# Will this change to a Trainium2 kernel pass its check?

The kernel runs 3 model parts in a row (gemma, jetmoe, whisper) on the 8 cores of one Trainium2 chip. It is written with Tile and Bass and kept as a source tree under src/, which a build step joins into one file. The check builds it, runs it in the instruction-level simulator with the race detector on, and compares the outputs with a reference. The source before the change passes.

## The change

~~~diff
--- a/src/common/exchange.py
+++ b/src/common/exchange.py
@@ -2,7 +2,7 @@
 from concourse.kernels.custom_comms import collective
 from src.common.base import ALL, ALU
 from src.common.peers import Peers
-RING = 51
+RING = 55
 EVERY_ENGINE = 16
 class Net:
     def __init__(self, tc):
@@ -87,6 +87,21 @@
         self._close()
         if not wait:
             self.at_root.append((arrived, own))
+    def debug_mark(self, dst, src):
+        slots = [self.arrivals.pop(0) for _ in range(8)]
+        for arm, rank in self.peers.arms():
+            to, mask = self.peers.reach(arm, 0)
+            self.cc.remote_dma_fused([self._transfer(to, mask, [(dst(rank), src)], slots[rank])])
+        self._close()
+        self.marks = getattr(self, "marks", []) + [slots]
+    def debug_wait(self, dst, n):
+        marks, self.marks = self.marks[:n], self.marks[n:]
+        for arm, rank in self.peers.arms():
+            if not rank:
+                for slots in marks:
+                    for r in range(8):
+                        to, mask = self.peers.reach(self.peers.by_logical[arm.logical + r], 0)
+                        self.cc.wait_inc(slots[r], mask.bit_count(), acquire=[dst])
     def _wait_at_root(self, arrived, own, mask, buffers):
         increments = self.peers.root_increments + own * mask.bit_count()
         self.cc.wait_inc(arrived, increments, acquire=list(buffers))
--- a/src/gemma/order.py
+++ b/src/gemma/order.py
@@ -1,5 +1,5 @@
 from src.common.arena import Space
-from src.common.base import F32, N_CORES, P
+from src.common.base import BF16, F32, N_CORES, P
 from src.common.exchange import Exchange
 from src.common.handover import Handed
 from src.common.matmul import keep_warm, make_zeros
@@ -118,6 +118,13 @@
     k.free("wo")
     load_down(k, [("wo", 8)])
     send_hidden(k, 0, 0, 0)
+    k.dbg = k.program.arena.place("dbg", [1, 6, 8, 2], BF16, 212288)
+    k.dbg_src = k.program.arena.place("dbg_src", [1, 16], BF16, 212288 + 256)
+    k.nc.vector.memset(k.dbg_src[:], 0.0)
+    k.program.ex_dbg = k.ex_dbg = Exchange(k.net, [k.dbg[:]], sends=16, lanes=0, stream="dbg")
+    k.program.dbg_mark = lambda m: k.ex_dbg.debug_mark(lambda r: k.dbg[:, m, r, :], k.dbg_src[:, 0:2])
+    k.program.dbg_wait = lambda n: k.ex_dbg.debug_wait(k.dbg[:], n)
+    k.program.dbg_mark(0)
     send_hidden(k, 0, 1, 1)
     play((u[3], 1), s[2], u[2])
     send_hidden(k, 0, 2, 2)
--- a/src/jetmoe/order.py
+++ b/src/jetmoe/order.py
@@ -96,6 +96,8 @@
     keep_own_rows(k)
     gate_section(k, p)
     sent = shared_gather_send(k)
+    k.program.dbg_wait(1)
+    k.program.dbg_mark(3)
     load_window_starts(k)
     up_start_section(k, p)
     for arrival in sent:
--- a/src/whisper/order.py
+++ b/src/whisper/order.py
@@ -45,6 +45,7 @@
     out()
     qkv_bias(k)
     load_qkv(k, after=keep_warm(k, 5, 7))
+    k.program.dbg_wait(1)
     k.ex = Exchange(k.net, [tile[:] for tile in k.remote], sends=20, lanes=1, tally=True)
     yield
     k.ex.everyone(k.hello[:], k.second[:], repeat="R p q -> S (R p) q")
~~~

## Review

The diff adds debug_mark and debug_wait in src/common/exchange.py, which src/gemma/order.py calls on an Exchange, and raises RING from 51 to 55. This read of that file asks how arrival semaphores are made and popped, and what _close and _transfer do.

~~~text
$ cat -n src/common/exchange.py | sed -n '1,80p'
1	import concourse.bass as bass
2	from concourse.kernels.custom_comms import collective
3	from src.common.base import ALL, ALU
4	from src.common.peers import Peers
5	RING = 51
6	EVERY_ENGINE = 16
7	class Net:
8	    def __init__(self, tc):
9	        self.tc, self.nc, self.peers, self.opened = tc, tc.nc, Peers(tc), 0
10	    def block(self, buffers, slots, stream):
11	        n = slots if self.opened else RING
12	        self.opened += 1
13	        return self.tc.collective(replica_groups=ALL, shared_outs=list(buffers), sems=n, stream=stream)
14	class Exchange:
15	    def __init__(self, net, buffers, sends, lanes, stream=None, tally=False):
16	        self.tc, self.nc, self.peers = net.tc, net.nc, net.peers
17	        self.block = net.block(buffers, sends + lanes, stream)
18	        self.cc = self.block.__enter__()
19	        slots = list(self.cc.sems)[-(sends + lanes) :]
20	        self.arrivals, self.lanes, self.tally = slots[:sends], slots[sends:], tally
21	        self.unread = []
22	        self.to_root = []
23	        self.at_root = []
24	    def _lane(self, wanted=True):
25	        if not wanted:
26	            return None
27	        lane = self.lanes.pop(0)
28	        self.lanes.append(lane)
29	        while not self.tally and any(u[0] is lane for u in self.unread):
30	            self._settle_oldest()
31	        return lane
32	    def _close(self):
33	        if self.block is not None:
34	            self.block.__exit__(None, None, None)
35	            self.block = None
36	    def _sent(self, lane, count, sources):
37	        self._close()
38	        if lane is not None:
39	            self.unread.append((lane, count, sources))
40	    @property
41	    def last_send(self):
42	        return self.cc.last_trigger
43	    def everyone(self, dst, src, announce=True, lane=True, **pattern):
44	        arrived, lane = self.arrivals.pop(0), self._lane(lane)
45	        how = {} if lane is None else {"local_sem": lane}
46	        inc = self.cc.remote_dma_broadcast_einops(dst, src, remote_sem=arrived, **how, **pattern)
47	        self._sent(lane, self.nc.gpsimd.remote_dma_broadcast_local_sem_inc, [src])
48	        if announce:
49	            self.announce((arrived, inc, [dst]))
50	        return arrived, inc, [dst]
51	    def scatter(self, dst, src, pattern, **how):
52	        return self.everyone(dst, src, rearrange=pattern, **how)
53	    def gather(self, dst, src):
54	        free = " ".join("abcd"[: len(src.shape) - 1])
55	        return self.everyone(dst, src, repeat=f"R p {free} -> S p R {free}")
56	    def announce(self, arrival):
57	        sem, inc, buffers = arrival
58	        self.cc.wait_inc(sem, inc, acquire=buffers)
59	    def _transfer(self, to, mask, pieces, arrived):
60	        pieces = [([src], [bass.Dst(dst, rid=to.rid, pnc=to.pnc, write_sem=arrived.sem)]) for dst, src in pieces]
61	        return bass.RemoteDMATransfer(dma_engine_mask=mask, pieces=pieces, alu_op=bass.HOSTGEN_ALU_COPY)
62	    def pair(self, moves):
63	        arrived, lane = self.arrivals.pop(0), self._lane()
64	        share = EVERY_ENGINE // len(moves(0))
65	        for arm, rank in self.peers.arms():
66	            transfers = []
67	            for n, (flip, pieces) in enumerate(moves(rank % 2)):
68	                to, mask = self.peers.reach(arm, rank ^ flip)
69	                mine = sum(1 << e for e in range(n * share, (n + 1) * share))
70	                assert mask & mine == mine, (arm.logical, mask)
71	                transfers.append(self._transfer(to, mine, pieces, arrived))
72	            self.cc.remote_dma_fused(transfers, local_sem=lane)
73	        every = [piece for parity in range(2) for _, pieces in moves(parity) for piece in pieces]
74	        self._sent(lane, EVERY_ENGINE, [src for _, src in every])
75	        self.announce((arrived, EVERY_ENGINE, [dst for dst, _ in every]))
76	    def root(self, pieces, buffers, lane=True, own=False, wait=True):
77	        arrived, lane = self.arrivals.pop(0), self._lane(lane)
78	        if lane is not None:
79	            self.to_root.append((lane, [src for _, src in pieces(0)]))
80	        for arm, rank in self.peers.arms():
~~~

Lines 10-23 show that the first block gets RING semaphores and later blocks get sends + lanes, that arrivals are the head of the last slots, and that _close at 32-35 exits the block once. The hazards to weigh so far are bytes shared by dbg at 212288, the semaphore count, and the block order. From the diff hunk at gemma/order.py 118, this read asks what lives around that point.

~~~text
$ cat -n src/gemma/order.py | sed -n '84,150p'
84	    share(k, 1, "y")
85	    run(o[2])
86	    keep_warm(k, 5, 5)
87	    residual(k, 0)
88	    run(o[3], 1)
89	    share(k, 2, "y")
90	    mlp_input(k, 0)
91	    run(o[3])
92	    residual(k, 1)
93	    share(k, 3, "y")
94	    keep_warm(k, 6, 5)
95	    share(k, 0, "x")
96	    mlp_input(k, 1)
97	    load_gate_up(k, 1, k.last_x1T)
98	    keep_warm(k, 4, 5)
99	    residual(k, 2)
100	    share(k, 1, "x")
101	def first_group(k):
102	    k.free("hid0", "hid1", "hid2", "hid3")
103	    k.hid = {(t, g): k.tile(f"hid{t}", f"hid{t}{g}", [P, N_CORES, 3, P]) for t in range(NT) for g in range(NG)}
104	    s = [mlp_scale(k, t) for t in range(NT)]
105	    u = [gate_up(k, 0, t, t) for t in range(NT)]
106	    run(u[0], 1)
107	    share(k, 2, "x")
108	    mlp_input(k, 2)
109	    run(u[0], 1)
110	    residual(k, 3)
111	    play((u[0], 1), (s[0], 1))
112	    share(k, 3, "x")
113	    mlp_input(k, 3)
114	    play((u[1], 1), s[0], u[0], (u[1], 1), (s[1], 1), (u[1], 1), s[1], u[1], (u[2], 3), (s[2], 1))
115	    k.ex.settle()
116	    k.ex_hid = Exchange(k.net, [tile[:] for tile in k.hid.values()], sends=12, lanes=5, stream="hid")
117	    load_gate_up(k, 2, None)
118	    k.free("wo")
119	    load_down(k, [("wo", 8)])
120	    send_hidden(k, 0, 0, 0)
121	    send_hidden(k, 0, 1, 1)
122	    play((u[3], 1), s[2], u[2])
123	    send_hidden(k, 0, 2, 2)
124	    play((u[3], 1), (s[3], 1), (u[3], 1), s[3], u[3])
125	    send_hidden(k, 0, 3, 3)
126	    k.free("w0")
127	    load_down(k, [("w0", 21)])
128	def other_groups(k):
129	    for n in range(NT, NG * NT):
130	        g, t = divmod(n, NT)
131	        if n >= len(k.hid_mine):
132	            k.ex_hid.release(k.hid_mine[n % len(k.hid_mine)])
133	        gate_up_pipeline(k, g, t, n)
134	        send_hidden(k, g, t, n)
135	        if n == 7:
136	            k.free("w1")
137	            load_down(k, [("w1", 7)])
138	            yield
139	def output(k, first):
140	    k.free("w2", "wr")
141	    k.y_mine = [k.tile("w2", f"y_mine{t}", [P, COLS]) for t in range(NT - 1)]
142	    k.row["z"] = k.tile("w2", "row_z", [P, P], F32)
143	    k.y_all = [k.tile("w2", f"y{t}", [P, N_CORES, COLS], at=GEMMA_Y[0] - GEMMA["w2"][0] + t * 2 * D) for t in range(NT)]
144	    k.zg = [k.tile("wr", f"zg{t}", [P, COLS], F32) for t in range(NT - 1)] + [k.tile("wr", "zg3", [P, COLS])]
145	    k.zg_all = k.tile("wr", "zg_all", [P, N_CORES, COLS])
146	    k.rows["z"] = k.tile("wr", "rows_z", [P, P], F32)
147	    k.ex_out = Exchange(k.net, [tile[:] for tile in (*k.y_all, k.rows["z"], k.zg_all)], sends=9, lanes=9, stream="out")
148	    products = [down(k, t) for t in range(NT)]
149	    k.hidden_sent = next(products[0])
150	    run(products[1], 1)
~~~

The same read of src/common/exchange.py leaves the placement of dbg open: the diff puts it at byte 212288 with arena.place. This search asks where arena.place and the arena's limits are defined, which offsets near 212288 occur in src/, and which blocks are opened with Exchange.

~~~text
$ grep -rnE 'def place|class Arena|21[0-9]{4}|20[4-9][0-9]{3}|Exchange\(|ARENA|TOP =|LIMIT|212 \*|208 \*' src
src/jetmoe/order.py:77:    k.ex = Exchange(k.net, remote, sends=3 + len(BATCHES) + 2, lanes=len(BATCHES) + 1)
src/jetmoe/order.py:127:    k.ex_root = Exchange(k.net, [k.y[:]], sends=len(BATCHES) * TB, lanes=len(BATCHES), stream="root")
src/jetmoe/plan.py:11:def place_tiles(k):
src/whisper/order.py:48:    k.ex = Exchange(k.net, [tile[:] for tile in k.remote], sends=20, lanes=1, tally=True)
src/gemma/order.py:28:    k.ex = Exchange(k.net, [tile[:] for tile in early], sends=24, lanes=6, stream="early")
src/gemma/order.py:116:    k.ex_hid = Exchange(k.net, [tile[:] for tile in k.hid.values()], sends=12, lanes=5, stream="hid")
src/gemma/order.py:147:    k.ex_out = Exchange(k.net, [tile[:] for tile in (*k.y_all, k.rows["z"], k.zg_all)], sends=9, lanes=9, stream="out")
src/gemma/plan.py:4:def place_tiles(k):
src/common/arena.py:2:SBUF_BYTES = 212992
src/common/arena.py:12:class Arena:
src/common/arena.py:15:    def place(self, name, shape, dtype, at):
src/common/plan.py:2:CONST = (210688, 2304)
src/common/plan.py:30:    "next": (208128, 2560),
src/common/plan.py:41:    "x": (208128, 2560),
src/build.py:181:    def place(name):
~~~

The search showed SBUF_BYTES 212992 in src/common/arena.py line 2 and CONST at 210688 with size 2304 in src/common/plan.py line 2, so the range 210688 to 212992 contains 212288. This read asks what else is laid in that range by the plan.

~~~text
$ cat -n src/common/plan.py | sed -n '1,60p'
1	from src.common.arena import check_apart
2	CONST = (210688, 2304)
3	GEMMA = {
4	    "h2": (0, 18432),
5	    "hid0": (18432, 18432),
6	    "hid1": (36864, 18432),
7	    "hid2": (55296, 18432),
8	    "hid3": (73728, 18432),
9	    "wo": (92160, 9216),
10	    "wr": (101376, 9216),
11	    "w0": (110592, 24576),
12	    "w1": (135168, 24576),
13	    "w2": (159744, 24576),
14	    "keep": (184320, 26368),
15	}
16	GEMMA_Y = (162176, 18432)
17	JETMOE = {
18	    "ring": (0, 90112),
19	    "hs_all": (90112, 11264),
20	    "mine2": (105472, 1024),
21	    "mine0": (159744, 1536),
22	    "xT": (110592, 16384),
23	    "recv": (126976, 8192),
24	    "rows": (135168, 8064),
25	    "ws": (143232, 11264),
26	    "early": (154496, 5248),
27	    "x": (162176, 18432),
28	    "late": (180608, 3712),
29	    "keep": (184320, 23808),
30	    "next": (208128, 2560),
31	}
32	DENSE = {"w": (110592, 24576), "hid": (143232, 11264), "x": (188416, 19712)}
33	WHISPER = {
34	    "remote": (0, 32768),
35	    "first": (32768, 57344),
36	    "memT": (90112, 15360),
37	    "late": (106496, 28672),
38	    "early": (135168, 8064),
39	    "wide": (143232, 15744),
40	    "work": (180608, 27520),
41	    "x": (208128, 2560),
42	}
43	GEMMA_BANKS = {
44	    "xT": (0, 1, 6), "rot": 7, "k": 2, "v": 3, "q": (4, 5),
45	    "scores": 6, "turned": 1, "mix": 7,
46	    "gain": (2, 3), "y": (2, 3), "row_y": 1, "row_x": 1, "sum_y": 0, "sum_x": 6, "x1T": 0, "r2": 6,
47	    "w_gate": (4, 2), "w_up": (5, 3),
48	    "w_gate_piped": (0, 2, 4), "w_up_piped": (1, 3, 5),
49	    "y2": (6, 5), "row_z": (0, 0, 0, 1), "sum_z": (7, 2, 7, 0),
50	}
51	DOWN_BANKS = ((0, 3), (3, 3), (6, 3), (9, 3), (12, 2), (14, 2))
52	CUT_BANKS = ({"vector": 0, "scalar": 1}, {"vector": 2, "scalar": 3}, {"vector": 4}, {"scalar": 5})
53	TURN_BANKS = ((6, 7), (6, 7), (0, 1), (4, 5))
54	SUM_BANKS = ({"vector": 2, "scalar": 3}, {"vector": 6, "scalar": 7}, {"vector": 0}, {"scalar": 1})
55	WHISPER_BANKS = {
56	    "b_qkv": 2, "columns": 5,
57	    "x_own": 3, "hT": (7, 5), "qk": 6, "v": 7, "qk_turned": 5, "qkc_turned": 7,
58	    "self_scores": (6, 5, 7), "self_P": 6, "self_mix": 5,
59	    "project": (5, 6), "gram": 7,
60	    "memT": (0, 1),
~~~

The same search named src/common/arena.py lines 2, 12 and 15, but did not show how tiles placed over one another are ordered. This read asks whether place checks overlap and what type of tile it returns.

~~~text
$ cat -n src/common/arena.py | sed -n '1,60p'
1	from src.common.base import BF16, BYTES, F32, product
2	SBUF_BYTES = 212992
3	N_BANKS = 8
4	BANK_BYTES = 2048
5	def rounded(n, to=32):
6	    return (n + to - 1) // to * to
7	def overlap(a, b):
8	    return a[0] < b[0] + b[1] and b[0] < a[0] + a[1]
9	def check_apart(one, other):
10	    shared = [(a, b) for a in one for b in other if overlap(a, b)]
11	    assert not shared, shared
12	class Arena:
13	    def __init__(self, sbuf, psum):
14	        self.sbuf, self.psum, self.count = sbuf, psum, 0
15	    def place(self, name, shape, dtype, at):
16	        size = product(shape[1:]) * BYTES[dtype]
17	        assert 0 <= at and at + size <= SBUF_BYTES and at % 32 == 0, (name, at, size)
18	        return self.sbuf.tile(list(shape), dtype, name=name, offset=at)
19	    def bank(self, name, shape, dtype, bank):
20	        size = product(shape[1:]) * BYTES[dtype]
21	        assert bank * BANK_BYTES + size <= N_BANKS * BANK_BYTES, (name, bank, size)
22	        self.count += 1
23	        return self.psum.tile(list(shape), dtype, name=f"{name}_{self.count}", offset=bank * BANK_BYTES)
24	class Space:
25	    def __init__(self, arena, layer, regions, banks):
26	        self.arena, self.layer, self.regions, self.banks = arena, layer, regions, banks
27	        ranges = sorted(regions.values())
28	        for n, one in enumerate(ranges):
29	            check_apart([one], ranges[n + 1 :])
30	        assert sum(ranges[-1]) <= SBUF_BYTES, (layer, ranges[-1])
31	        self.used = dict.fromkeys(regions, 0)
32	    def tile(self, region, name, shape, dtype=BF16, at=None):
33	        first, size = self.regions[region]
34	        need = rounded(product(shape[1:]) * BYTES[dtype])
35	        if at is None:
36	            at = self.used[region]
37	            self.used[region] += need
38	        assert at + need <= size, (self.layer, region, name, at, need, size)
39	        return self.arena.place(f"{self.layer}_{name}", shape, dtype, first + at)
40	    def lay(self, owner, region, dtype=BF16, **shapes):
41	        for name, shape in shapes.items():
42	            if isinstance(shape, tuple):
43	                tiles = [self.tile(region, f"{name}{i}", shape[1], dtype) for i in range(shape[0])]
44	            else:
45	                tiles = self.tile(region, name, shape, dtype)
46	            setattr(owner, name, tiles)
47	    def free(self, *regions):
48	        for region in regions:
49	            self.used[region] = 0
50	    def bank(self, role, shape, dtype=F32, turn=0):
51	        banks = role if isinstance(role, int) else self.banks[role]
52	        if not isinstance(banks, int):
53	            banks = banks[turn % len(banks)]
54	        return self.arena.bank(f"{self.layer}_{role}", shape, dtype, banks)
~~~

The same search placed CONST in src/common/plan.py but did not show its users. This search asks where CONST or the arena's place is used across src/.

~~~text
$ grep -rnE 'CONST|\.place\(|arena|"const"|'"'"'const'"'"'|ones|ident' src
src/jetmoe/dispatch.py:22:        k.nc, [place[:, j, :] for j in range(ND // 2)], [blocks[:, j, :] for j in range(ND // 2)], k.const.ident
src/jetmoe/down.py:60:        turn(nc, [tb[:, ts(a, P)] for a in range(n)], blocks, k.const.ident, raises=(p, [p.turned[g]]))
src/jetmoe/down.py:71:    done[p.rows[N_GROUPS - 1], 2] += [k.yw, k.const.ident, k.hid, *k.ps]
src/jetmoe/owners.py:69:    turn(nc, [wt[:, ts(u, OWN)] for u in range(2)], blocks, k.const.ident)
src/jetmoe/fallback.py:3:from src.common.arena import Space
src/jetmoe/fallback.py:35:        tile = Space(k.program.arena, "dense", DENSE, {}).tile
src/jetmoe/fallback.py:64:        turn(nc, [turned], [s.h[:].rearrange("p (q j) -> p j q", j=ND)[:, j, :]], k.const.ident)
src/jetmoe/shared.py:35:    last = turn(nc, turned, [hs[:, 0:FSA], hs[:, FSA:FSL]], k.const.ident)
src/jetmoe/order.py:1:from src.common.arena import Space
src/jetmoe/order.py:27:        super().__init__(program, "jetmoe", Space(program.arena, "jetmoe", JETMOE, {}))
src/jetmoe/routed.py:69:    used = [k.hsT, k.hs_last, k.sg_last, k.rstd, k.const.ident, *k.ring.slots, k.sg, k.hT, k.gT, k.slot_rstd, *k.ps]
src/whisper/cross_attn.py:37:    turn(nc, [pp[:, n, :] for n in range(6)], [k.P[j][:, ts(6 * g + n, 128)] for n in range(6)], k.const.ident)
src/whisper/cross_attn.py:63:    nc.tensor.matmul(so[:, T : T + TC], lhsT=k.const.ones[:120, :], rhs=k.c_RC[:], start=True, stop=True)
src/whisper/cross_kv.py:25:            k.last = turn(nc, [pt[:, a, :] for a in range(5)], blocks, k.const.ident)
src/whisper/mlp.py:20:    turn(nc, [pt[:, m, :] for m in range(2)], [k.x2f[:, m, :] for m in range(2)], k.const.ident32)
src/whisper/mlp.py:31:    bc_ps, ident = [], k.const.ident[:T, :T]
src/whisper/mlp.py:33:        scaled(nc, engine, dg[:, c, 0, :], ident, col)
src/whisper/mlp.py:34:        return lambda: diagonal_rest(nc, dg[:, c, 1, :], ident, col, dg[:, c, 0, :])
src/whisper/mlp.py:36:        bc_ps.append(spread_diagonals(k, "ln3", [dg[:, c, n, :] for n in range(2)], k.const.ones[:T, :]))
src/whisper/order.py:2:from src.common.arena import Space
src/whisper/order.py:28:        super().__init__(program, "whisper", Space(program.arena, "whisper", WHISPER, WHISPER_BANKS))
src/whisper/project.py:9:    turn(k.nc, [pt[:, m, :] for m in range(2)], [k.x[:, own_columns(k, m)] for m in range(2)], k.const.ident)
src/whisper/vectors.py:24:            out=k.every16[:], in_=k.const.ident[:].rearrange("p (r s) -> p s r", s=16), axis=AX.X, op=ALU.add
src/whisper/vectors.py:52:        nc.tensor.matmul(ps[:, a, :], lhsT=rows[:, a::NK], rhs=k.const.ident[:n, :n], start=True, stop=True)
src/whisper/vectors.py:61:        one = k.const.ones[0:1, 0:1]
src/whisper/vectors.py:74:                ps[:, m, 0:4], lhsT=k.rowsB[:, own_columns(k, m)], rhs=k.const.ident[:4, :4], start=True, stop=True
src/whisper/vectors.py:76:            nc.tensor.matmul(ps[:, m, 4:7], lhsT=k.rowsO[:, m::2], rhs=k.const.ident[:3, :3], start=True, stop=True)
src/whisper/self_attn.py:26:        turn(nc, [ps[:, n, :] for n in range(len(tiles))], [k.xn[:, a::NK] for a in tiles], k.const.ident)
src/whisper/self_attn.py:55:        turn(k.nc, [ptc[0:32, n, :], ptc[32:64, n, :]], blocks, k.const.ident)
src/whisper/self_attn.py:68:    accumulate(k.nc, s, [(k.const.ident[:T, :T], k.mask[:]), (q, kk)])
src/whisper/cross_query.py:15:        nc.vector.tensor_copy(k.row_of[:, n, :], k.const.ident[0:2, n : n + 1].broadcast_to([2, T]))
src/whisper/cross_query.py:47:    turn(nc, [pt[:]], [k.cq[:, bass.ds(k.o_at, 128)]], k.const.ident)
src/whisper/cross_query.py:52:    picked = k.const.ident[:T, bass.ds(k.t_at, TC)]
src/gemma/norm.py:23:    return rsqrt_of_shares(k, k.rows[n][eight, :], k.const.ones32[eight, 0:1], r, EPS, f"sum_{n}", turn=t)
src/gemma/order.py:1:from src.common.arena import Space
src/gemma/order.py:23:        super().__init__(program, "gemma", Space(program.arena, "gemma", GEMMA, GEMMA_BANKS))
src/gemma/order.py:31:    k.const.make_ones()
src/gemma/order.py:36:    k.const.make_identity()
src/gemma/order.py:40:    k.const.make_identity32()
src/gemma/qkv.py:7:    k.nc.scalar.activation(out=k.junk[:, 0:1], in_=k.const.ones32[:, 0:1], func=ACTF.Exp)
(90 lines in all)
~~~

The plan showed CONST spans bytes 210688 to 212992 and WHISPER x ends at 210688; place in src/common/arena.py lines 15 to 18 checks the size and alignment only. Which tiles fill CONST, and in which sizes, those results did not show. This search asks for the code that makes these tiles and where program holds them.

~~~text
$ grep -rnE 'CONST\b|def make_|class Const|\.place\(|Arena\(|ones32 ?=|ident32 ?=|zeros ?=|class Program|"const"|make_zeros|k\.const ?=|self\.const' src
src/jetmoe/route.py:7:def make_constants(k):
src/jetmoe/order.py:5:from src.common.matmul import make_zeros
src/jetmoe/order.py:36:    make_zeros(k, "late")
src/whisper/order.py:5:from src.common.matmul import keep_warm, make_zeros
src/whisper/order.py:40:    make_zeros(k, "first")
src/gemma/norm.py:5:def make_gain(k, name, raw, shape):
src/gemma/norm.py:9:def make_row_gain(k, name, i):
src/gemma/order.py:5:from src.common.matmul import keep_warm, make_zeros
src/gemma/order.py:34:    make_zeros(k, "w2")
src/gemma/attention.py:7:def make_mask(k):
src/common/arena.py:39:        return self.arena.place(f"{self.layer}_{name}", shape, dtype, first + at)
src/common/constants.py:2:from src.common.plan import CONST
src/common/constants.py:24:class Constants:
src/common/constants.py:26:        self.nc, self.arena, self.at, self.built = tc.nc, arena, CONST[0], set()
src/common/constants.py:28:        self.ident32 = self._place("ident32", [P, P], F32)
src/common/constants.py:30:        self.ones32 = self._place("ones32", [P, P], F32)
src/common/constants.py:34:        assert self.at <= sum(CONST)
src/common/constants.py:35:        return self.arena.place(f"const_{name}", shape, dtype, at)
src/common/constants.py:40:    def make_ones(self):
src/common/constants.py:44:    def make_identity(self):
src/common/constants.py:49:    def make_identity32(self):
src/common/plan.py:2:CONST = (210688, 2304)
src/common/matmul.py:38:def make_zeros(k, region, columns=512):
src/common/matmul.py:39:    k.zeros = k.tile(region, "zeros", [P, columns])
src/common/program.py:6:class Program:
src/common/program.py:9:        self.arena = Arena(sbuf, psum)
src/common/program.py:10:        self.const = Constants(tc, self.arena)
src/common/program.py:25:        self.const, self.stream, self.net = program.const, program.stream, program.net
~~~

The read of src/gemma/order.py lines 84 to 150 showed settle at 115 and the hid block at 116, but not what is laid by place_tiles in src/gemma/plan.py, named at line 4 by the earlier search. This read asks whether gemma tiles use the constant range.

~~~text
$ cat -n src/gemma/plan.py | sed -n '1,60p'
1	from functools import partial
2	from src.common.base import F32, N_CORES, P, ts
3	from src.gemma.config import COLS, D, FC, HD, KD, NT, T
4	def place_tiles(k):
5	    lay = partial(k.space.lay, k)
6	    lay("hid0", x=(NT, [P, D]))
7	    lay("hid1", xT=(2, [P, KD, 256]))
8	    lay("hid2", wq=[P, KD, HD], wk=[P, KD, P], wv=[P, KD, P])
9	    lay("hid3", mixT=(NT, [P, N_CORES, 2, P]))
10	    lay("wo", wo=[P, 16, COLS])
11	    lay("h2", h_main=(NT, [P, 16, P]), h_rest=(NT, [P, 2, P]))
12	    lay("w1", rot_raw=[P, 2, NT, P], g2_raw=[1, 2, COLS], cs=[P, 3, T], rot=[P, 2, NT, P])
13	    lay("w1", k_raw=(2, [P, 2, 256]), kT=(2, [P, 2, 256]), v=(2, [P, 2, 2, P]))
14	    lay("w1", tmp_k=(2, [P, 2, 256]), tmp_q=(2, [P, 2, P]), q_raw=(2, [P, 2, P]))
15	    lay("w2", k_mine=(2, [P, 256]), v_mine=(2, [P, 2, P]), qT=(NT, [P, 2, P]), mix=(NT, [P, 2, P]))
16	    lay("w2", F32, tanh=(2, [P, 384]), yg=(NT, [P, COLS]))
17	    lay("w2", p=(2, [P, 384]), pT=(2, [P, 384]), junk_x=[P, D])
18	    lay("keep", ga_raw=[P, KD], xs=[P, NT, COLS], gm_raw=[P, 2], gr_raw=[16, 2], junk=[P, COLS], x1=[P, NT, COLS])
19	    lay("keep", F32, sx=[P, NT], sx_eps=[P, NT], ra=[P, NT], r2=[P, NT, P], diag=[P, P], gate=[P, 3, P])
20	    lay("keep", F32, st=(2, [P, 8]), shares=(NT, [P, 8]), r=(NT, [P, 8]))
21	    lay("keep", x1T=(NT, [P, 2, P]), x1rT=(NT, [16, 2, P]), gelu=(2, [P, 3, P]), up=(2, [P, 3, P]))
22	    lay("keep", hid_mine=(5, [P, 3, P]))
23	    k.row = {n: k.tile("keep", f"row_{n}", [P, P], F32) for n in "yx"}
24	    k.rows = {n: k.tile("keep", f"rows_{n}", [P, P], F32) for n in "yx"}
25	    k.w_rest = {name: k.tile("wr", f"{name}_rest", [P, 2, FC]) for name in ("w_gate", "w_up")}
26	    for name in ("w_gate", "w_up"):
27	        gate_up_columns(k, name, 0)
28	def gate_up_columns(k, name, g):
29	    w = k.w_all[name, g] = k.tile(f"w{g}", f"{name}{g}", [P, 16, 384])
30	    k.w_main[name, g] = [w[:, :, ts(j, P)] for j in range(3)]
31	    return w
~~~

The search answers who fills CONST: Constants in src/common/constants.py, starting at CONST[0] by line 26 and bounded by line 34; its full tile list was not shown. The plan for gemma lays tiles by named region and does not name CONST. This read asks for each constant tile's size, hence its last byte against 212288.

~~~text
$ cat -n src/common/constants.py | sed -n '1,60p'
1	from src.common.base import ALU, BF16, F32, P
2	from src.common.plan import CONST
3	MASKED = -(2.0**100)
4	def select(pool, ap, keep, fill, base, row, column):
5	    steps = (column,) if isinstance(column, int) else column
6	    pattern = [[step, n] for step, n in zip(steps, ap.shape[1:])]
7	    return pool.affine_select(
8	        out=ap, in_=ap, pattern=pattern, compare_op=keep, fill=fill, base=base, channel_multiplier=row
9	    )
10	def diagonal(pool, ap, shift=0):
11	    return select(pool, ap, ALU.not_equal, 1.0, -shift, 1, -1)
12	def less_than(pool, ap, column):
13	    pool.memset(ap, 1.0)
14	    return select(pool, ap, ALU.is_ge, 0.0, -1, -1, column)
15	def identity(pool, ap):
16	    pool.memset(ap, 0.0)
17	    return diagonal(pool, ap)
18	def up_to_diagonal(pool, ap):
19	    pool.memset(ap, 0.0)
20	    return select(pool, ap, ALU.is_ge, MASKED, 0, 1, -1)
21	def beyond_diagonal(pool, ap):
22	    pool.memset(ap, 0.0)
23	    return select(pool, ap, ALU.is_ge, MASKED, -1, -1, 1)
24	class Constants:
25	    def __init__(self, tc, arena):
26	        self.nc, self.arena, self.at, self.built = tc.nc, arena, CONST[0], set()
27	        self.ident = self._place("ident", [P, P], BF16)
28	        self.ident32 = self._place("ident32", [P, P], F32)
29	        self.ones = self._place("ones", [P, P], BF16)
30	        self.ones32 = self._place("ones32", [P, P], F32)
31	        self.minus_half = self._place("minus_half", [P, 1], F32)
32	    def _place(self, name, shape, dtype):
33	        at, self.at = self.at, self.at + max(32, shape[1] * (2 if dtype == BF16 else 4))
34	        assert self.at <= sum(CONST)
35	        return self.arena.place(f"const_{name}", shape, dtype, at)
36	    def _first(self, name):
37	        new = name not in self.built
38	        self.built.add(name)
39	        return new
40	    def make_ones(self):
41	        if self._first("ones"):
42	            self.nc.vector.memset(self.ones32[:], 1.0)
43	            self.nc.vector.memset(self.ones[:], 1.0)
44	    def make_identity(self):
45	        if self._first("ident"):
46	            pool = self.nc.gpsimd
47	            identity(pool, self.ident[:])
48	            pool.memset(self.minus_half[:], -0.5)
49	    def make_identity32(self):
50	        if self._first("ident32"):
51	            self.nc.vector.tensor_copy(self.ident32[:], self.ident[:])
~~~

The read of src/gemma/plan.py left open how the added block interacts with the semaphores and the queue. From the call tc.collective in src/common/exchange.py line 13, this search asks where the library defines collective and its stream and sems rules.

~~~text
$ grep -rnE 'def |class |assert |raise |release_stream|stream' lib/concourse/kernels/custom_comms.py
grep: lib/concourse/kernels/custom_comms.py: No such file or directory
~~~

Line 31 of src/common/constants.py ends the constants at 210688 + 256 + 512 + 256 + 512 + 32 = 212256, before dbg at 212288; dbg needs 6*8*2*2 = 192 bytes and dbg_src starts at 212544, so no shared bytes were found. The named library path did not exist, so the semaphore question stays open. This search asks where lib/ defines collective's semaphore ring and its reuse rule.

~~~text
$ grep -rnE 'def collective\(|class .*Collective|_sem_ring|sem_ring|sems: int|sems\[|def wait_inc|def remote_dma_fused|sems=|ring_pos|next_sem|streams?\[' lib/concourse
(library or docs, not printed)
~~~

The search pointed to lib/concourse/bass.py lines 1727 to 1797, where lists of semaphores are returned as sems[:count] and a stream is named at 1768, but it did not show the reuse rule itself. This read asks which rule decides the semaphores of a later block with another stream, and so whether RING at 55 keeps live counts apart.

~~~text
$ cat -n lib/concourse/bass.py | sed -n '1722,1800p'
(library or docs, not printed)
~~~

The lines of lib/concourse/bass.py showed lists of semaphores kept by key but not the reuse rule between streams, so the question about RING at 55 is not answered. The memory hazard is closed by lines read; the semaphore hazard and the queue order stay open.

## Verdict

1. The change adds a dbg tile, a dbg_src tile, a further block, of stream dbg, with 16 arrival slots, two rounds of small sends to rank 0 and two waits there; RING goes from 51 to 55.
2. Memory, closed: src/common/constants.py lines 26 to 33 end the constants at 210688 + 256 + 512 + 256 + 512 + 32 = 212256. The dbg tile takes 212288 to 212480 (6*8*2*2 = 192 bytes), and dbg_src takes 212544 to 212576. The regions in src/common/plan.py for GEMMA, JETMOE, DENSE and WHISPER end at or below 210688, and SBUF_BYTES is 212992. Both offsets are multiples of 32, as src/common/arena.py line 17 requires.
3. Data order, partly open: the memset precedes the send in program order, and the diff shows no later write to dbg_src. Round 3 writes dbg[:, 3], while the wait for round 0 acquires the whole dbg tile; the lines that decide this were not read.
4. Semaphores, open and heaviest: src/common/exchange.py lines 11 to 20 give the first block RING slots and have dbg ask for 16. Round 0's 8 dbg slots stay pending through the out block until the wait in jetmoe, and round 3's 8 from there until the wait in whisper. The reuse rule was not read; RING 55 likely keeps live slots apart.
5. Order, open: the waits come well after the sends in program order and concern rank 0, so a cycle is unlikely. The result is likely a pass.

Forecast: passes.

## The check

~~~text
tile_stack_gemma_jetmoe_whisper.py: 50 modules, 3129 lines
Relative error of output 0 in the simulator: 7.891e-03
Relative error of output 1 in the simulator: 8.938e-03
Relative error of output 2 in the simulator: 1.003e-02
1 passed
~~~

## What the pass rests on

The check answered the open question: the changed kernel passes, with relative errors near 1e-2 or less. The offset 212288 keeps dbg past the last constant, minus_half, which ends at 212256. This search asks how src/ creates the sbuf pool and where minus_half and ones32 are read, to see what an overlap would meet.

~~~text
$ grep -rnE 'minus_half|ones32|tile_pool|_pool\(|sbuf ?=|as sbuf|sbuf,|release|dbg' src
src/main.py:10:    with tc.sbuf_pool(name="sbuf", bufs=1) as sbuf, tc.psum_pool(name="psum", bufs=1) as psum:
src/main.py:11:        run_layers(Program(tc, ins, outs, list(SPECS), sbuf, psum))
src/jetmoe/order.py:99:    k.program.dbg_wait(1)
src/jetmoe/order.py:100:    k.program.dbg_mark(3)
src/whisper/order.py:48:    k.program.dbg_wait(1)
src/gemma/norm.py:23:    return rsqrt_of_shares(k, k.rows[n][eight, :], k.const.ones32[eight, 0:1], r, EPS, f"sum_{n}", turn=t)
src/gemma/order.py:121:    k.dbg = k.program.arena.place("dbg", [1, 6, 8, 2], BF16, 212288)
src/gemma/order.py:122:    k.dbg_src = k.program.arena.place("dbg_src", [1, 16], BF16, 212288 + 256)
src/gemma/order.py:123:    k.nc.vector.memset(k.dbg_src[:], 0.0)
src/gemma/order.py:124:    k.program.ex_dbg = k.ex_dbg = Exchange(k.net, [k.dbg[:]], sends=16, lanes=0, stream="dbg")
src/gemma/order.py:125:    k.program.dbg_mark = lambda m: k.ex_dbg.debug_mark(lambda r: k.dbg[:, m, r, :], k.dbg_src[:, 0:2])
src/gemma/order.py:126:    k.program.dbg_wait = lambda n: k.ex_dbg.debug_wait(k.dbg[:], n)
src/gemma/order.py:127:    k.program.dbg_mark(0)
src/gemma/order.py:139:            k.ex_hid.release(k.hid_mine[n % len(k.hid_mine)])
src/gemma/order.py:171:            k.ex_out.release(k.x1)
src/gemma/qkv.py:7:    k.nc.scalar.activation(out=k.junk[:, 0:1], in_=k.const.ones32[:, 0:1], func=ACTF.Exp)
src/gemma/oproj.py:32:    ps = spread_diagonals(k, "r2", [k.diag[:]], k.const.ones32[:])
src/common/arena.py:13:    def __init__(self, sbuf, psum):
src/common/arena.py:14:        self.sbuf, self.psum, self.count = sbuf, psum, 0
src/common/constants.py:30:        self.ones32 = self._place("ones32", [P, P], F32)
src/common/constants.py:31:        self.minus_half = self._place("minus_half", [P, 1], F32)
src/common/constants.py:42:            self.nc.vector.memset(self.ones32[:], 1.0)
src/common/constants.py:48:            pool.memset(self.minus_half[:], -0.5)
src/common/exchange.py:122:    def release(self, tile):
src/common/program.py:7:    def __init__(self, tc, ins, outs, order, sbuf, psum):
src/common/program.py:9:        self.arena = Arena(sbuf, psum)
src/common/norms.py:7:    exponent = const.minus_half[0 : x.shape[0]]
~~~

The earlier read of src/common/arena.py line 18 showed sbuf.tile called with offset, but not what Tile does when a tile is placed over a live one. This search asks where the library documents offset and the overlap of tiles.

~~~text
$ grep -rnE 'overlap.*(tile|offset)|offset=.*tile|potentially conflicting|waiting for tile slot|explicit offset' lib/concourse/tile.py
(nothing)
~~~

The search showed the exponent taken from minus_half at src/common/norms.py line 7 and one pool for SBUF at src/main.py line 10; no line of lib/concourse/tile.py matched the pattern searched. This search asks in docs/ how a tile placed over a live one waits.

~~~text
$ grep -rnE 'offset=|overlapping tile|overlaps|waiting for.*release|released|after (its|the) release' docs
(library or docs, not printed)
~~~

The same search showed the exponent taken from minus_half in src/common/norms.py at line 7, but not the instruction that reads it. This read asks which engine reads it.

~~~text
$ cat -n src/common/norms.py | sed -n '1,40p'
1	from src.common.base import ACTF, ALU, AX, P
2	from src.common.evacuate import copy
3	from src.common.matmul import accumulate
4	def square_sum(nc, junk, values, total, scale=1.0):
5	    return nc.scalar.activation(out=junk, in_=values, func=ACTF.Square, scale=scale, accum_out=total)
6	def rsqrt_by_power(nc, out, x, const):
7	    exponent = const.minus_half[0 : x.shape[0]]
8	    if x.shape[1] > 1:
9	        exponent = exponent.to_broadcast(list(x.shape))
10	    return nc.gpsimd.tensor_tensor(out=out, in0=x, in1=exponent, op=ALU.pow)
11	def rsqrt_by_root(nc, out, root, x, scale, eps):
12	    nc.scalar.activation(root, x, ACTF.Sqrt, scale=scale, bias=eps)
13	    return nc.vector.reciprocal(out, root)
14	def rsqrt_by_log(nc, out, x, eps=None):
15	    bias = {} if eps is None else {"bias": eps}
16	    nc.scalar.activation(out=out, in_=x, func=ACTF.Ln, scale=1.0, **bias)
17	    return nc.scalar.activation(out=out, in_=out, func=ACTF.Exp, scale=-0.5)
18	def row_moments(nc, out, partial, x, width=512):
19	    parts = range(0, x.shape[1], width)
20	    for n, lo in enumerate(parts):
21	        nc.vector.bn_stats(out=partial[:, n, :], in_=x[:, lo : min(lo + width, x.shape[1])])
22	    return nc.vector.bn_aggr(out=out, in_=partial)
23	def share_column(k, exchange, column, row, rows, bank, turn=0):
24	    ps = k.bank(bank, [1, P], turn=turn)
25	    k.nc.tensor.matmul(ps[:], column, k.const.ident32[:], start=True, stop=True)
26	    last = copy(k.nc, "scalar", row, ps[:])
27	    exchange.everyone(rows, row, repeat="R p q -> S (R p) q")
28	    return last
29	def rsqrt_of_shares(k, rows, ones, scratch, eps, bank, turn=0):
30	    ps = k.bank(bank, [P, 1], turn=turn)
31	    k.last_sum = k.nc.tensor.matmul(ps[:], rows, ones, start=True, stop=True)
32	    k.nc.vector.tensor_scalar_add(scratch[:, 0:1], ps[:], eps)
33	    rsqrt_by_power(k.nc, scratch[:, 1:2], scratch[:, 0:1], k.const)
34	    return scratch[:, 1:2]
35	def share_moments(k, exchange, halves, width, st, junk, shares, bank):
36	    nc, tokens = k.nc, halves[0].shape[1]
37	    gram = k.bank(bank, [tokens, tokens + 1])
38	    for n, half in enumerate(halves):
39	        how = dict(stop=n == len(halves) - 1, skip_group_check=True)
40	        nc.tensor.matmul(gram[:, 0:tokens], lhsT=half, rhs=half, start=n == 0, **how)
~~~

The norms lines showed gpsimd reading minus_half at line 10. The docs search pointed to docs/trainium-docs/programming-models/02-tile.md line 48, on waits that Tile adds for overlapping hand-placed tiles. This read asks whether new tiles' remote writes wait.

~~~text
$ cat -n docs/trainium-docs/programming-models/02-tile.md | sed -n '46,68p'
(library or docs, not printed)
~~~

The page said that a tile placed with offset= is first written only after the last use of every tile that had been written before it on the same bytes. The ident constant starts at 210688 and src/jetmoe and src/whisper use it after dbg is placed. This run asks what follows when dbg shares its bytes.

The offset 212288 keeps dbg beyond minus_half, which ends at 212256, so no first write to dbg waits for a constant. At 210688 dbg lies on the first 192 bytes of ident. By the rule on hand-placed tiles, the first write to dbg must wait for the last use of ident, and src/jetmoe/shared.py line 35 and src/whisper/self_attn.py line 55 use ident later, on work that comes after that write. The scheduler should find this cycle at the build and refuse the kernel.

~~~diff
--- a/src/gemma/order.py
+++ b/src/gemma/order.py
@@ -118,7 +118,7 @@
     k.free("wo")
     load_down(k, [("wo", 8)])
     send_hidden(k, 0, 0, 0)
-    k.dbg = k.program.arena.place("dbg", [1, 6, 8, 2], BF16, 212288)
+    k.dbg = k.program.arena.place("dbg", [1, 6, 8, 2], BF16, 210688)
     k.dbg_src = k.program.arena.place("dbg_src", [1, 16], BF16, 212288 + 256)
     k.nc.vector.memset(k.dbg_src[:], 0.0)
     k.program.ex_dbg = k.ex_dbg = Exchange(k.net, [k.dbg[:]], sends=16, lanes=0, stream="dbg")
~~~

A deadlock at the build is likely: Tile's scheduler should report a tile slot of dbg waiting for the release of const_ident, whose later uses stand behind the sends into dbg. The simulator should not start.

~~~text
tile_stack_gemma_jetmoe_whisper.py: 50 modules, 3129 lines
E   concourse.bass_interp.DeadlockException: Deadlock detected!
E   Tile gemma_w_down29_2987 (needed by I-12823, InstRemoteWaitInc from src/common/sections.py:27) is waiting for a slot of tag 'offset=135168 bytes=1152 bufs=1 align_bytes=32' of pool 'sbuf' (bufs=1); live tiles on the bytes of that tag's free slots: gemma_w_gate1_1640.
E   Tile dbg_2133 (needed by I-2137, InstRemoteDMABroadcastHostgenTriggerAnt from src/common/exchange.py:18) is waiting for a slot of tag 'offset=210688 bytes=192 bufs=1 align_bytes=32' of pool 'sbuf' (bufs=1); live tiles on the bytes of that tag's free slots: const_ident_100.
E   If tiles on the same bytes must be live at the same time, give one of them other bytes, for example with offset= or a larger ring window.
Core 0 deadlocked waiting for tile slot gemma_w_down29_2987 (space=SB, bytes=147456, tag=Some("offset=135168 bytes=1152 bufs=1 align_bytes=32_sbuf_95")) in I-12823
Core 0 deadlocked waiting for tile slot dbg_2133 (space=SB, bytes=24576, tag=Some("offset=210688 bytes=192 bufs=1 align_bytes=32_sbuf_95")) in I-2137
(cores stuck: [0]; every core's waits and its program are in check.log)
1 failed
~~~

## Why

In src/common/constants.py the constants end at byte 212256. The changed src/gemma/order.py puts dbg at 212288 to 212480 and dbg_src at 212544, so neither shares bytes with a constant, and the check passed. With only the offset of dbg moved to 210688, the build stopped with a deadlock: dbg_2133, needed by the trigger I-2137, waited for a slot whose bytes the live const_ident_100 held, and src/jetmoe/shared.py line 35 uses ident after that trigger in program order. The message also names a wait of gemma_w_down29_2987. No run isolates RING at 55, the reuse of semaphores, or the sends and waits, so their share in the pass stays open. In these runs, dbg past the constants' bytes held and dbg on ident's bytes failed at the build; before the change, too, the constants lay apart from the planned regions.

Read before the verdict: src/common/exchange.py:1-80, src/gemma/order.py:84-150, src/common/plan.py:1-60, src/common/arena.py:1-60, src/gemma/plan.py:1-60, src/common/constants.py:1-60, lib/concourse/bass.py:1722-1800.
